# Will this change to a Trainium2 kernel pass its check?

The kernel runs 3 model parts in a row (beit, qwen317, starcoder3) on the 8 cores of one Trainium2 chip. It is written with Tile and Bass and kept as a source tree under src/, which a build step joins into one file. The check builds it, runs it in the instruction-level simulator with the race detector on, and compares the outputs with a reference. The source before the change passes.

## The change

~~~diff
--- a/src/beit/config.py
+++ b/src/beit/config.py
@@ -4,6 +4,6 @@
 EPS = 1e-6
 SCALE = 0.125
 ORDER = (3, 4, 0, 1, 2)
-UNITS = ((3, 1), (4, 1), (0, 3))
-UNIT_OF = (0, 1, 2, 2, 2)
+UNITS = ((3, 1), (4, 1), (0, 2), (2, 1))
+PLACE = ((0, 0), (1, 0), (2, 0), (2, 1), (3, 0))
 
--- a/src/beit/down.py
+++ b/src/beit/down.py
@@ -1,4 +1,4 @@
-from src.beit.config import KH, UNIT_OF
+from src.beit.config import KH, PLACE
 from src.beit.plan import W_DN
 from src.common import groups, parts, stream
 def emit(k, n, g, v, q):
@@ -11,6 +11,6 @@
     groups.tokens(k, [ps[:, 0:512], ps[:, 512:1024]], lambda kt: k["hidT"][:, n % 2, kt, :], lambda kt, h: k["b_wdn"][:, kt, h * 512 : h * 512 + 512], KH)
     sem, value = groups.free(g)
     parts.pack(k, ps, ("mm", g + 1), sem, q)
-    u, at = UNIT_OF[n], max(n - 2, 0) * 128
+    u, at = PLACE[n][0], PLACE[n][1] * 128
     parts.send(k, (sem, value + 2), q, k[f"bs{u}"][:, :, at : at + 128], f"x.s{u}")
 
--- a/src/beit/ln_in.py
+++ b/src/beit/ln_in.py
@@ -32,6 +32,8 @@
     k.pe.wait_ge(k.s["l.act"], i + 1)
     if i >= 2:
         k.pe.wait_ge(k.s["l.ev"], i - 1)
+    if i == 1:
+        k.pe.wait_ge(k.s["l.fold"], 2)
     out = k.ps[3][:].bitcast(BF)[:, (i % 2) * 1024 : (i % 2) * 1024 + 1024]
     for kt in range(KT):
         t = k.pe.transpose(out[:, kt * 128 : kt * 128 + 128], k["xn"][:, i % 2, kt * 128 : kt * 128 + 128], k["ident"][:])
@@ -39,12 +41,9 @@
 def copy_out(k, i):
     out = k.ps[3][:].bitcast(BF)[:, (i % 2) * 1024 : (i % 2) * 1024 + 1024]
     dst = k["hc"][:, i].rearrange("p k t -> p (k t)")
-    if i % 2:
-        k.act.wait_ge(k.s["l.ev"], i)
-        after(k.act.copy(out=dst, in_=out), k.s["l.pe"], i + 1).then_inc(k.s["l.ev"], 1)
-    else:
-        k.dve.wait_ge(k.s["l.ev"], i)
-        after(k.dve.tensor_copy(out=dst, in_=out), k.s["l.pe"], i + 1).then_inc(k.s["l.ev"], 1)
+    eng, copy = (k.act, k.act.copy) if i == 3 else (k.dve, k.dve.tensor_copy)
+    eng.wait_ge(k.s["l.ev"], i)
+    after(copy(out=dst, in_=out), k.s["l.pe"], i + 1).then_inc(k.s["l.ev"], 1)
 def biases(k):
     pe = k.pe
     pe.wait_ge(k.s["c.gT"], 2)
@@ -60,8 +59,8 @@
     k.dve.wait_ge(k.s["l.fold"], 1)
     k.dve.tensor_scalar(out=k["bqs"][:], in0=k.ps[3][:, 512:513], scalar1=SCALE, scalar2=None, op0=ALU.mult)
     k.dve.tensor_copy(out=k["bcol"][:], in_=k.ps[3][:, 512:515]).then_inc(k.s["l.fold"], 1)
-def fold(k, kt, eng):
+def fold(k, kt):
     w, g = k["b_wqkv"][:, kt, :], k["gT"][:, kt : kt + 1]
-    i = k.act.activation(out=w, in_=w, func=ACTF.Copy, scale=g) if eng is k.act else k.pool.tensor_scalar(out=w, in0=w, scalar1=g, scalar2=None, op0=ALU.mult)
+    i = k.dve.tensor_scalar(out=w, in0=w, scalar1=g, scalar2=None, op0=ALU.mult) if kt < KT // 2 else k.act.activation(out=w, in_=w, func=ACTF.Copy, scale=g)
     after(i, k.s["l.fold"], 2).then_inc(k.s["l.fold"], 1)
 
--- a/src/beit/mid.py
+++ b/src/beit/mid.py
@@ -3,10 +3,10 @@
 from src.common.core import ALU
 from src.common.norms import STEPS
 from src.common.order import after
-from src.common.vectors import BLOCKS, gain
+from src.common.vectors import BEIT, gain
 def prepare(k):
     g = k.pool
-    g.wait_ge(k.s["c.vec"], 16 * BLOCKS)
+    g.wait_ge(k.s["c.vec"], 16 * BEIT)
     g.tensor_tensor(out=k["bl"][:], in0=gain(k, "beit_b_o"), in1=gain(k, "beit_ls_a"), op=ALU.mult).then_inc(k.s["o.pl"], 1)
     g.tensor_tensor(out=k["bm"][:], in0=gain(k, "beit_b_down"), in1=gain(k, "beit_ls_m"), op=ALU.mult).then_inc(k.s["o.pl"], 1)
     g.wait_ge(k.s["c.xo"], 128)
--- a/src/beit/oproj.py
+++ b/src/beit/oproj.py
@@ -1,4 +1,4 @@
-from src.beit.config import UNIT_OF
+from src.beit.config import PLACE
 from src.beit.plan import W_O
 from src.beit.scores import READ
 from src.common import parts, stream
@@ -10,6 +10,6 @@
         i = k.pe.matmul(k.ps[2][:, h * 512 : h * 512 + 512], k["mixT"][:, n % 2, :], k["b_wo"][:, h * 512 : h * 512 + 512], start=True, stop=True)
     i.then_inc(k.s["a.op"], 1)
     parts.pack(k, k.ps[2], ("a.op", n + 1), "r2", n)
-    u, at = UNIT_OF[n], max(n - 2, 0) * 128
+    u, at = PLACE[n][0], PLACE[n][1] * 128
     parts.send(k, ("r2", 2 * (READ + n + 1)), n, k[f"bs{u}"][:, :, at : at + 128], f"x.s{u}")
 
--- a/src/beit/plan.py
+++ b/src/beit/plan.py
@@ -13,12 +13,11 @@
 ]
 FFN = [("fc", (128, 2, KT, 128), BF), ("hid", (128, 2, HID), BF), ("hidT", (128, 2, KH, 128), BF)]
 SEMS = ("c.x0", "c.x1", "c.x2", "c.x3", "c.x4", "c.xo", "c.pb", "l.dv", "l.pl", "l.act", "l.pe", "l.ev", "l.fold", "q.pe", "a.sc", "a.mx", "a.av", "a.dv", "a.t1", "a.me", "a.op", "o.pl")
-FAR = tuple(f"x.s{n}" for n in range(3)) + tuple(f"x.g{n}" for n in range(3)) + ("x.y0",)
+FAR = tuple(f"x.s{n}" for n in range(4)) + tuple(f"x.g{n}" for n in range(4)) + ("x.y0",)
 def place(k):
     arena.place(k, WEIGHTS, arena.WA, arena.WB)
-    for n, (_, tiles) in enumerate(UNITS):
-        arena.place(k, [(f"fr{n}", (128, 8, tiles * 128), BF)], arena.AGX + 2 * n * arena.KIB, arena.RSX)
-        arena.place(k, [(f"bs{n}", (128, 8, tiles * 128), BF)], arena.RSX + 2 * n * arena.KIB, arena.PART)
+    for name, at, limit in (("fr", arena.AGX, arena.RSX), ("bs", arena.RSX, arena.PART)):
+        arena.place(k, [(f"{name}{n}", (128, 8, tiles * 128), BF) for n, (_, tiles) in enumerate(UNITS)], at, limit)
     arena.place(k, FIRST + ATTEND, arena.WD, arena.OWN)
     arena.place(k, FFN, arena.LIVE, arena.END)
 def loads(k):
--- a/src/beit/qkv.py
+++ b/src/beit/qkv.py
@@ -16,12 +16,11 @@
     last = TILES - 1 if not odd else TILES - 2
     sel, w = slice(odd, TILES, 2), (TILES - odd + 1) // 2
     src = lambda n: k.ps[n][:, odd * 512 : odd * 512 + w * 128].rearrange("p (i t) -> p i t", t=128)
-    for h in range(2):
-        e = slice(h * DH, h * DH + DH)
-        i = k.act.activation(out=k["qz"][e, h, sel, :], in_=src(0)[e], func=ACTF.Identity, bias=k["bqs"][e, :], scale=SCALE)
-        after(i, k.s["q.pe"], last + 1)
-    i.then_inc(k.s["r0"], 1)
+    i = k.act.activation(out=k["qz"][0:DH, 0, sel, :], in_=src(0)[0:DH], func=ACTF.Identity, bias=k["bqs"][0:DH, :], scale=SCALE)
+    after(i, k.s["q.pe"], last + 1).then_inc(k.s["r0"], 1)
+    i = k.dve.tensor_scalar(out=k["qz"][DH:128, 1, sel, :], in0=src(0)[DH:128], scalar1=SCALE, scalar2=k["bqs"][DH:128, :], op0=ALU.mult, op1=ALU.add)
+    after(i, k.s["q.pe"], last + 1).then_inc(k.s["r0"], 1)
     i = k.dve.tensor_scalar(out=k["kT"][:, sel, :], in0=src(1), scalar1=k["bcol"][:, 1:2], scalar2=None, op0=ALU.add)
-    after(i, k.s["q.pe"], last + 1).then_inc(k.s["r1"], 1)
-    after(k.act.copy(out=k["v"][:, sel, :], in_=src(2)), k.s["q.pe"], last + 1).then_inc(k.s["r2"], 1)
+    after(i, k.s["q.pe"], last + 1).then_inc(k.s["r1"], 2)
+    after(k.act.copy(out=k["v"][:, sel, :], in_=src(2)), k.s["q.pe"], last + 1).then_inc(k.s["r2"], 2)
 
--- a/src/beit/scores.py
+++ b/src/beit/scores.py
@@ -2,7 +2,7 @@
 from src.common.consts import FILLED
 from src.common.core import ACTF, ALU, AX
 from src.common.order import after
-READ = 1
+READ = 2
 def matmul(k, n, head):
     pe, ps, i = k.pe, k.ps[head], ORDER[n]
     pe.wait_ge(k.s[f"r{head}"], 2 * (READ + n))
--- a/src/beit/up.py
+++ b/src/beit/up.py
@@ -1,26 +1,27 @@
-from src.beit.config import HID, KH, KT, UNIT_OF
+from src.beit.config import HID, KH, KT, PLACE
 from src.beit.plan import W_UP
 from src.common import groups, stream, turn, unfold
 from src.common.core import ACTF
 from src.common.order import after
-def emit(k, n, g):
+def emit(k, n, g, w):
     if n >= 2:
         k.dve.wait_ge(k.s["mm"], UP_GROUP[n - 2] + 1)
-    at = max(n - 2, 0) * 128
-    unfold.emit(k, k["fc"][:, n % 2], k[f"fr{UNIT_OF[n]}"][:, :, at : at + 128], KT, f"x.g{UNIT_OF[n]}", 16)
+    (u, place), slot = PLACE[n], n % 2
+    at = place * 128
+    unfold.emit(k, k["fc"][:, slot], k[f"fr{u}"][:, :, at : at + 128], KT, f"x.g{u}", 16)
     groups.begin(k, g)
     out = groups.pair(k, g)[:, 0:HID]
     if n == 0:
         k.pe.wait_ge(k.s["c.row2"], 32)
     groups.add_row(k, out, k["row_beit_b_up"][:])
-    k.pe.wait_ge(k.s["uf"], n + 1)
+    k.pe.wait_ge(k.s["uf"], w + 1)
     before = (lambda kt: [stream.need(k, W_UP[kt // 4 * 2 + c]) for c in range(2)]) if n == 0 else None
-    groups.tokens(k, [out], lambda kt: k["fc"][:, n % 2, kt, :], lambda kt, _: k["b_wup"][:, kt, :], KT, False, before)
+    groups.tokens(k, [out], lambda kt: k["fc"][:, slot, kt, :], lambda kt, _: k["b_wup"][:, kt, :], KT, False, before)
     sem, value = groups.free(g)
     after(k.act.activation(out=k["hid"][:, n % 2, :], in_=out, func=ACTF.Gelu_apprx_tanh), k.s["mm"], g + 1).then_inc(k.s[sem], 2)
 def turn_hidden(k, n, g, v):
     sem, value = groups.free(g)
     k.pe.wait_ge(k.s[sem], value + 2)
     turn.emit(k, v, k["hidT"][:, n % 2].rearrange("p b t -> p (b t)"), k["hid"][:, n % 2, :], KH)
-UP_GROUP = (0, 1, 4, 5, 7)
+UP_GROUP = (0, 2, 4, 5, 16)
 
--- a/src/common/arena.py
+++ b/src/common/arena.py
@@ -2,7 +2,7 @@
 from src.common.core import BF, F32
 KIB = 1024
 CONST = 16512
-WA = CONST + 18 * KIB
+WA = CONST + 17 * KIB
 WB = WA + 24 * KIB
 WC = WB + 24 * KIB
 WD = WC + 12 * KIB
@@ -10,8 +10,8 @@
 AGX = OWN + 15 * KIB
 RSX = AGX + 18 * KIB
 PART = RSX + 16 * KIB
-LIVE = PART + 8 * KIB
-END = CONST + 207 * KIB
+LIVE = PART + 10 * KIB
+END = CONST + 207 * KIB + 512
 def size(shape, dtype):
     n = 4 if dtype == F32 else 2
     for d in shape[1:]:
--- a/src/common/consts.py
+++ b/src/common/consts.py
@@ -4,7 +4,7 @@
 SEMS = ("c.dve", "c.pool")
 TABLE = [
     ("ident", (128, 128), BF), ("anti", (128, 128), BF), ("mask", (128, 128), BF), ("same", (128, 16), F32), ("mean8", (128, 128), F32),
-    ("ones", (1, 512), BF), ("mhalf", (128, 4), F32), ("warm", (128, 512), BF),
+    ("ones", (1, 512), BF), ("mhalf", (128, 4), F32), ("warm", (128, 512), BF), ("tiny", (128, 8), F32),
 ]
 FILLED = 8
 def emit(k):
@@ -23,6 +23,8 @@
     after(v.tensor_reduce(out=k["same"][:], in_=ident, axis=AX.X, op=ALU.add), k.s["c.pool"], 1).then_inc(dv, 1)
     wide = k["same"][:].unsqueeze(1).to_broadcast([128, 8, 16])
     after(v.tensor_scalar(out=k["mean8"][:].rearrange("p (c t) -> p c t", t=16), in0=wide, scalar1=0.125, scalar2=None, op0=ALU.mult), dv, FILLED + 1).then_inc(dv, 1)
+def table(k, func):
+    k.act.activation(out=k["tiny"][:, 0:1], in_=k["mhalf"][:, 0:1], func=func)
 def busy(k, count, out):
     for _ in range(count):
         k.pe.matmul(out, k["warm"][:, 0:128], k["warm"][:], start=True, stop=True, skip_group_check=True)
--- a/src/common/groups.py
+++ b/src/common/groups.py
@@ -1,5 +1,5 @@
 from src.common.order import RING, after
-USED = 6
+USED = 7
 def pair(k, g):
     return k.ps[g % 3]
 def free(g):
--- a/src/common/order.py
+++ b/src/common/order.py
@@ -1,6 +1,6 @@
 GE = "sem-ge"
 RING = ("r0", "r1", "r2")
-PARTS = 4
+PARTS = 5
 SHARED = RING + ("mm", "tp", "tb", "uf", "ow.pe", "ow.dv", "ow.pl") + tuple(f"ls{n}" for n in range(PARTS)) + ("hs0", "hs1")
 def alloc(k, names):
     for n in names:
--- a/src/common/stream.py
+++ b/src/common/stream.py
@@ -2,12 +2,12 @@
 def alloc(k):
     for r in range(RING):
         k.s[f"w{r}"] = k.tc.alloc_semaphore(f"w{r}")
-def issue(k, first, loads):
+def issue(k, first, loads, depth):
     for n, (dst, src, guard) in enumerate(loads):
         load = first + n
         sem = k.s[f"w{load % RING}"]
-        if load >= RING:
-            k.sp.wait_ge(sem, 16 * (load // RING))
+        if load >= depth:
+            k.sp.wait_ge(k.s[f"w{(load - depth) % RING}"], 16 * ((load - depth) // RING + 1))
         for name, value in guard or ():
             k.sp.wait_ge(k.s[name], value)
         k.sp.dma_start(out=dst, in_=src).then_inc(sem, 16)
--- a/src/common/vectors.py
+++ b/src/common/vectors.py
@@ -3,12 +3,12 @@
     ("beit_b_o", 1), ("beit_ls_a", 1), ("beit_g_m", 1), ("beit_b_m", 1), ("beit_b_down", 1), ("beit_ls_m", 1),
     ("qwen317_g_a", 2), ("qwen317_g_m", 2), ("starcoder3_g_m", 3), ("starcoder3_b_m", 3), ("starcoder3_b_down", 3),
 ]
-BLOCKS = sum(h for _, h in VECS)
-WIDTH = 128 * BLOCKS
+WIDTH = 128 * sum(h for _, h in VECS)
+BEIT, LATER = 6, 13
 COLS = ("beit_g_a", "beit_b_a")
 ROWS = [("beit_b_q", 128), ("beit_b_k", 128), ("beit_b_v", 128), ("beit_b_up", 512), ("starcoder3_b_up", 768)]
 TABLE = [("gains", (128, WIDTH), BF), ("gab", (8, 256), BF), ("gT", (128, 8), F32), ("gqk", (128, 256), BF)] + [("row_" + n, (1, w), BF) for n, w in ROWS]
-SEMS = ("c.ga", "c.vec", "c.row", "c.row2", "c.pe", "c.gT", "c.gqk")
+SEMS = ("c.ga", "c.vec", "c.vec2", "c.row", "c.row2", "c.pe", "c.gT", "c.gqk")
 def at(name):
     start = 0
     for n, h in VECS:
@@ -22,13 +22,15 @@
 def load_columns(k, queue):
     for n, name in enumerate(COLS):
         queue.dma_start(out=k["gab"][:, n * 128 : n * 128 + 128], in_=k.ins[name].rearrange("(c j) -> c j", c=8)).then_inc(k.s["c.ga"], 16)
-def load_gains(k, queue):
+def load_gains(k, queue, layer, sem):
     for name, h in VECS:
-        start, _ = at(name)
-        src = k.ins[name].rearrange("(h c j) -> h c j", h=h, c=8)
-        for n in range(h):
-            wide = src[n].unsqueeze(1).to_broadcast([8, 16, 128])
-            queue.dma_start(out=k["gains"][:, start + n * 128 : start + n * 128 + 128], in_=wide).then_inc(k.s["c.vec"], 16)
+        if name.startswith(layer):
+            start, _ = at(name)
+            src = k.ins[name].rearrange("(h c j) -> h c j", h=h, c=8)
+            for n in range(h):
+                wide = src[n].unsqueeze(1).to_broadcast([8, 16, 128])
+                queue.dma_start(out=k["gains"][:, start + n * 128 : start + n * 128 + 128], in_=wide).then_inc(k.s[sem], 16)
+def load_head_gains(k, queue):
     for n, name in enumerate(("qwen317_g_qn", "qwen317_g_kn")):
         wide = k.ins[name].rearrange("(o d) -> o d", o=1).to_broadcast([128, 128])
         queue.dma_start(out=k["gqk"][:, n * 128 : n * 128 + 128], in_=wide).then_inc(k.s["c.gqk"], 16)
--- a/src/qwen317/gate_up.py
+++ b/src/qwen317/gate_up.py
@@ -21,5 +21,5 @@
     sem, value = groups.free(g)
     k.pe.wait_ge(k.s[sem], value + 2)
     turn.emit(k, v, k["qhidT"][:, j, half * 3 : half * 3 + 3, :].rearrange("p b t -> p (b t)"), k["qhid"][:, half, :], 3)
-QKV_GROUP = (8, 9)
+QKV_GROUP = (6, 8)
 
--- a/src/qwen317/ln_in.py
+++ b/src/qwen317/ln_in.py
@@ -1,7 +1,10 @@
 from src.common import exchange, norms
 from src.common.norms import STEPS
+from src.common.vectors import LATER
 from src.qwen317.config import EPS
 def stats(k, j, u):
+    if j == 0:
+        k.dve.wait_ge(k.s["c.vec2"], 16 * LATER)
     norms.rms_stats(k, u, k["y0"][:, 3 + j, :], 128)
 def mean(k, j, u):
     norms.rms_mean(k, u, EPS)
--- a/src/qwen317/plan.py
+++ b/src/qwen317/plan.py
@@ -17,7 +17,7 @@
     arena.place(k, [("q_wg", (128, KT, HID), BF), ("q_wu", (128, KT, HID), BF)], arena.WD, arena.OWN)
     arena.place(k, [("q_wdn", (128, KH, 2048), BF)], arena.WA, arena.WB)
     at = arena.place(k, FFN, arena.LIVE + 8 * arena.KIB, arena.END)
-    arena.place(k, [("qsil", (128, 2, HALF), F32)], at, arena.END)
+    arena.place(k, [("qsil", (128, 2, HALF), BF)], at, arena.END)
     arena.place(k, [("qp", (128, CHUNKS, HEADS, 256), BF)], arena.RSX + 14 * arena.KIB, arena.PART)
     arena.place(k, [(f"qr{j}", (128, 8, 256), BF) for j in range(CHUNKS)], arena.AGX + 10 * arena.KIB, arena.RSX)
     for j, at in ((0, 0), (1, 10)):
--- a/src/schedule.py
+++ b/src/schedule.py
@@ -1,6 +1,7 @@
 from src import setup
 from src.beit import down, ln_in, mid, mix, oproj, out, plan as beit, qkv, scores, up
 from src.common import arena, consts, order, stream, vectors
+from src.common.core import ACTF
 from src.qwen317 import down as q_down, gate_up, ln_in as q_in, mid as q_mid, mix as q_mix, oproj as q_oproj, out as q_out
 from src.qwen317 import plan as qwen, qkv as q_qkv, scores as q_scores, tables
 from src.starcoder3 import down as s_down, ln_in as s_in, out as s_out, plan as star, up as s_up
@@ -27,10 +28,10 @@
     k.pool.sem_inc(k.s["d." + name], 1)
 def body(k):
     first = setup.first_loads(k)
+    first = stream.issue(k, first, beit.loads(k)[4:] + qwen.loads(k), 4)
     setup.later_loads(k)
-    first = stream.issue(k, first, beit.loads(k)[4:] + qwen.loads(k))
-    first = stream.issue(k, first, qwen.loads_ffn(k, {0: [("a.op", 5), ("x.g1", 16)], 6: [("x.q1", 16)], 24: [("mm", 17), ("x.qf1", 16)]}))
-    stream.issue(k, first, star.loads(k, {0: [("mm", 20)], 18: [("mm", 26)]}))
+    first = stream.issue(k, first, qwen.loads_ffn(k, {0: [("a.op", 5)], 24: [("mm", 20)]}), 2)
+    stream.issue(k, first, star.loads(k, {0: [("mm", 20)], 18: [("mm", 26)]}), 4)
     consts.emit(k)
     beit_qkv(k)
     mid.prepare(k)
@@ -41,33 +42,34 @@
     qwen_ffn(k)
     star_layer(k)
     collected(k, "y2c1", "x.y2c1", 3)
-    for name, count in [("ys", 15), ("hs0", SENDS[0]), ("hs1", SENDS[1])] + [(f"ls{n}", 6) for n in range(4)]:
+    for name, count in [("ys", 15), ("hs0", SENDS[0]), ("hs1", SENDS[1])] + [(f"ls{n}", 24 // 5 + (n < 24 % 5)) for n in range(5)]:
         k.pool.wait_ge(k.s[name], 16 * count)
-SENDS = (5, 4)
+SENDS = (5, 5)
 def beit_qkv(k):
     k.pe.wait_ge(k.s["c.dve"], 1)
-    consts.busy(k, 12, k.ps[2][:, 512:1024])
+    consts.busy(k, 22, k.ps[2][:, 512:1024])
     vectors.columns(k)
-    ln_in.stats(k, 0)
+    consts.means(k)
+    for i in range(2):
+        ln_in.stats(k, i)
+        ln_in.normalize(k, i)
     ln_in.biases(k)
-    ln_in.stats(k, 1)
-    for i in range(2):
-        ln_in.normalize(k, i)
-        for kt in range(2):
-            ln_in.fold(k, 4 * i + 2 * kt, k.act)
-            ln_in.fold(k, 4 * i + 2 * kt + 1, k.pool)
+    for kt in range(8):
+        ln_in.fold(k, kt)
     ln_in.turn(k, 0)
     ln_in.copy_out(k, 0)
     ln_in.turn(k, 1)
     ln_in.copy_out(k, 1)
-    qkv.matmul(k, 0)
     for i in range(2, 5):
         ln_in.stats(k, i)
         ln_in.normalize(k, i)
+        qkv.matmul(k, i - 2)
         ln_in.turn(k, i)
-        ln_in.copy_out(k, i)
-        qkv.matmul(k, i - 1)
-    consts.means(k)
+        if i == 2:
+            ln_in.copy_out(k, 2)
+    ln_in.copy_out(k, 3)
+    ln_in.copy_out(k, 4)
+    qkv.matmul(k, 3)
     qkv.copy_out(k, 1)
     qkv.matmul(k, 4)
     qkv.copy_out(k, 0)
@@ -82,85 +84,94 @@
             mix.flip(k, n - 1)
         if n < 4:
             scores.soft(k, n + 1, 0)
+        if n == 3:
+            mid.mean(k, 0, 0)
         mix.turn_head(k, n, 0)
-        if n == 3:
-            mid.total(k, 0, 0)
-        if n == 4:
-            mid.gather(k, 0, 0, 0)
         if n:
             oproj.emit(k, n - 1)
+        if n == 4:
+            mid.mean(k, 1, 1)
         mix.turn_head(k, n, 1)
         if n < 4:
             scores.matmul(k, n + 1, 1)
             scores.soft(k, n + 1, 1)
+        if n == 2:
+            mid.total(k, 0, 0)
         if n == 3:
-            mid.mean(k, 0, 0)
-        if n == 4:
+            mid.gather(k, 0, 0, 0)
+        mix.emit(k, n)
+        if n == 3:
             mid.total(k, 1, 1)
-        mix.emit(k, n)
-    mid.mean(k, 1, 1)
+    consts.table(k, ACTF.Gelu_apprx_tanh)
+    mid.gather(k, 1, 1, 0)
+def beit_ffn(k):
+    up.emit(k, 0, 0, 0)
     mix.flip(k, 4)
     oproj.emit(k, 4)
-    mid.gather(k, 1, 1, 0)
-def beit_ffn(k):
+    up.turn_hidden(k, 0, 0, 10)
     mid.total(k, 2, 2)
-    up.emit(k, 0, 0)
+    down.emit(k, 0, 1, 10, 5)
+    up.emit(k, 1, 2, 1)
     mid.mean(k, 2, 2)
-    up.emit(k, 1, 1)
+    up.turn_hidden(k, 1, 2, 11)
     mid.gather(k, 2, 2, 1)
-    up.turn_hidden(k, 0, 0, 10)
-    down.emit(k, 0, 2, 10, 5)
-    up.turn_hidden(k, 1, 1, 11)
     down.emit(k, 1, 3, 11, 6)
-    up.emit(k, 2, 4)
-    up.emit(k, 3, 5)
     hand_over(k, 0, 3)
-    up.turn_hidden(k, 2, 4, 12)
     q_in.mean(k, 0, 3)
-    down.emit(k, 2, 6, 12, 7)
+    up.emit(k, 2, 4, 2)
     q_in.gather(k, 0, 3, 1)
     hand_over(k, 1, 4)
-    up.turn_hidden(k, 3, 5, 13)
-    up.emit(k, 4, 7)
+    up.emit(k, 3, 5, 3)
     q_in.mean(k, 1, 4)
+    up.turn_hidden(k, 2, 4, 12)
 def hand_over(k, j, u):
     out.total(k, j, u, True)
     out.collect(k, j, u)
     q_in.stats(k, j, u)
 def qwen_attention(k):
-    q_qkv.matmul(k, 0, 8, 5)
+    q_qkv.matmul(k, 0, 6, 4)
     q_in.gather(k, 1, 4, 2)
-    q_qkv.rotate(k, 0, 8)
+    q_qkv.rotate(k, 0, 6)
+    down.emit(k, 2, 7, 12, 7)
     q_qkv.scale(k, 0)
-    up.turn_hidden(k, 4, 7, 14)
-    q_qkv.matmul(k, 1, 9, 6)
-    q_qkv.turn_rows(k, 0, 15)
-    q_scores.matmul(k, 0, 10, 15)
-    q_qkv.rotate(k, 1, 9)
-    q_scores.exp(k, 0, 10)
-    down.emit(k, 3, 11, 13, 8)
-    q_mix.divide(k, 0, 10)
+    up.turn_hidden(k, 3, 5, 13)
+    q_qkv.turn_rows(k, 0, 14)
+    q_qkv.matmul(k, 1, 8, 5)
+    q_scores.matmul(k, 0, 9, 14)
+    q_qkv.rotate(k, 1, 8)
+    q_scores.exp(k, 0, 9)
+    mid.total(k, 3, 5)
+    q_mix.divide(k, 0, 9)
+    q_mix.emit(k, 0, 15, 10)
     q_qkv.scale(k, 1)
-    q_mix.emit(k, 0, 16, 12)
-    q_qkv.turn_rows(k, 1, 17)
-    q_scores.matmul(k, 1, 13, 17)
+    q_oproj.emit(k, 0, 0, 10, 11, 8)
+    mid.mean(k, 3, 5)
+    q_oproj.emit(k, 0, 1, 10, 12, 9)
+    q_qkv.turn_rows(k, 1, 16)
+    q_scores.matmul(k, 1, 13, 16)
     q_scores.exp(k, 1, 13)
-    q_oproj.emit(k, 0, 0, 12, 14, 9)
-    q_oproj.emit(k, 0, 1, 12, 15, 10)
+    mid.gather(k, 3, 5, 2)
+    down.emit(k, 3, 14, 13, 10)
     q_mix.divide(k, 1, 13)
-    down.emit(k, 4, 16, 14, 11)
-    q_mix.emit(k, 1, 18, 17)
-    q_oproj.emit(k, 1, 0, 17, 18, 12)
-    q_oproj.emit(k, 1, 1, 17, 19, 13)
-    for j, (u, sends) in enumerate(((5, 2), (6, 3))):
-        q_mid.total(k, j, u)
-        q_mid.mean(k, j, u)
-        q_mid.gather(k, j, u, sends)
+    q_mix.emit(k, 1, 17, 15)
+    up.emit(k, 4, 16, 6)
+    q_oproj.emit(k, 1, 0, 15, 17, 11)
+    q_oproj.emit(k, 1, 1, 15, 18, 12)
+    consts.table(k, ACTF.Silu)
+    q_mid.total(k, 0, 6)
+    q_mid.mean(k, 0, 6)
+    up.turn_hidden(k, 4, 16, 18)
+    q_mid.gather(k, 0, 6, 3)
+    down.emit(k, 4, 19, 18, 13)
+    gate_up.rows(k, 0)
+    q_mid.total(k, 1, 7)
+    q_mid.mean(k, 1, 7)
+    q_mid.gather(k, 1, 7, 3)
 def qwen_ffn(k):
-    gate_up.rows(k, 0)
     gate_up.emit(k, 0, 0, 20, 7)
-    out.total(k, 2, 7, False)
-    out.collect(k, 2, 7)
+    for n in (2, 3):
+        out.total(k, n, n + 6, False)
+        out.collect(k, n, n + 6)
     gate_up.emit(k, 0, 1, 21, 7)
     gate_up.rows(k, 1)
     gate_up.turn_hidden(k, 0, 0, 20, 19)
@@ -170,36 +181,36 @@
     q_down.emit(k, 0, 1, 24, 20, 15)
     gate_up.turn_hidden(k, 1, 0, 22, 21)
     gate_up.emit(k, 1, 1, 25, 8)
-    q_out.total(k, 0, 8)
-    q_out.collect(k, 0, 8)
-    s_in.stats(k, 0, 8)
+    q_out.total(k, 0, 10)
+    q_out.collect(k, 0, 10)
+    s_in.stats(k, 0, 10)
     gate_up.turn_hidden(k, 1, 1, 25, 22)
     collected(k, "y0", "x.y0", 5)
-    s_in.mean(k, 0, 8)
+    s_in.mean(k, 0, 10)
     q_down.emit(k, 1, 0, 26, 22, 16)
-    s_in.gather(k, 0, 8, 4)
+    s_in.gather(k, 0, 10, 4)
     q_down.emit(k, 1, 1, 27, 22, 17)
 def star_layer(k):
     s_up.rows(k, 0)
     s_up.emit(k, 0, 28, 9)
-    q_out.total(k, 1, 9)
-    q_out.collect(k, 1, 9)
-    s_in.stats(k, 1, 9)
+    q_out.total(k, 1, 11)
+    q_out.collect(k, 1, 11)
+    s_in.stats(k, 1, 11)
     s_up.turn_hidden(k, 0, 0, 28, 23)
-    s_in.mean(k, 1, 9)
+    s_in.mean(k, 1, 11)
     s_up.turn_hidden(k, 0, 1, 28, 24)
-    s_in.gather(k, 1, 9, 3)
+    s_in.gather(k, 1, 11, 4)
     s_down.emit(k, 0, 0, 29, 24, 18)
     s_down.emit(k, 0, 1, 30, 24, 19)
     s_down.emit(k, 0, 2, 31, 24, 20)
     s_up.rows(k, 1)
     s_up.emit(k, 1, 32, 10)
     collected(k, "y1", "x.y1", 4)
-    s_out.emit(k, 0, 10)
+    s_out.emit(k, 0, 12)
     s_up.turn_hidden(k, 1, 0, 32, 25)
     s_up.turn_hidden(k, 1, 1, 32, 26)
     for h in range(3):
         s_down.emit(k, 1, h, 33 + h, 26, 21 + h)
     collected(k, "y2c0", "x.y2c0", 3)
-    s_out.emit(k, 1, 11)
+    s_out.emit(k, 1, 13)
 
--- a/src/setup.py
+++ b/src/setup.py
@@ -23,17 +23,21 @@
     vectors.load_rows(k, k.act, QKV_ROWS, "c.row")
     ln_in.load(k, k.sp, (0, 1))
     weights = beit.loads(k)
-    first = stream.issue(k, 0, weights[0:3])
+    first = stream.issue(k, 0, weights[0:3], 6)
     ln_in.load(k, k.sp, (2, 3, 4))
     row = k.ins["beit_pos_bias"]
     for head in range(2):
         src = bass.AP(tensor=row, offset=head * 1279, ap=[[1, 128], [1, 1152]])
         k.sp.dma_start(out=k["pb"][:, head, :], in_=src).then_inc(k.s["c.pb"], 16)
-    return stream.issue(k, first, weights[3:4])
-def later_loads(k):
-    vectors.load_gains(k, k.sp)
+    first = stream.issue(k, first, weights[3:4], 6)
+    vectors.load_gains(k, k.sp, "beit", "c.vec")
     ln_in.load_owned(k, k.sp)
     vectors.load_rows(k, k.sp, [n for n, _ in vectors.ROWS if n not in QKV_ROWS], "c.row2")
+    return first
+def later_loads(k):
+    vectors.load_head_gains(k, k.sp)
     tables.load(k, k.sp)
+    for layer in ("qwen317", "starcoder3"):
+        vectors.load_gains(k, k.sp, layer, "c.vec2")
 QKV_ROWS = ("beit_b_q", "beit_b_k", "beit_b_v")
 
~~~

## Review

The diff rewrites turn, copy_out and fold in src/beit/ln_in.py: it adds a wait for l.fold 2 at i == 1, moves copies between engines and splits the folds between dve and act. Which instructions increment l.act, l.ev, l.fold and l.pe in this file, and which columns of ps[3] does each one touch?

~~~text
$ cat -n src/beit/ln_in.py | sed -n '1,70p'
1	import concourse.bass as bass
2	from src.beit.config import EPS, KT, SCALE, TILES
3	from src.beit.plan import W_QKV
4	from src.common import stream
5	from src.common.core import ACTF, ALU, BF
6	from src.common.order import after
7	def load(k, queue, tiles):
8	    for i in tiles:
9	        queue.dma_start(out=k["x"][:, i, :], in_=k.ins["beit_x"][i * 128 : i * 128 + 128, :]).then_inc(k.s[f"c.x{i}"], 16)
10	def load_owned(k, queue):
11	    pid = queue.partition_id()
12	    x = k.ins["beit_x"].rearrange("(i t) (c j) -> c t i j", i=TILES, c=8)
13	    for c in range(8):
14	        queue.dma_start(out=k["xo"][c * 16 : c * 16 + 16, :, :], in_=x[c, bass.ds(pid * 16, 16), :, :]).then_inc(k.s["c.xo"], 16)
15	def stats(k, i):
16	    v, g, dv, pl, d = k.dve, k.pool, k.s["l.dv"], k.s["l.pl"], 4 * i
17	    st = k["st12"][:, i % 2, :]
18	    for n in range(2):
19	        after(v.bn_stats(out=st[:, n * 6 : n * 6 + 6], in_=k["x"][:, i, n * 512 : n * 512 + 512]), k.s[f"c.x{i}"], 16).then_inc(dv, 1)
20	    after(v.bn_aggr(out=k["mv2"][:, i, :], in_=st), dv, d + 2).then_inc(dv, 1)
21	    after(v.tensor_scalar(out=k["ve1"][:, i : i + 1], in0=k["mv2"][:, i, 1:2], scalar1=EPS, scalar2=None, op0=ALU.add), dv, d + 3).then_inc(dv, 1)
22	    nm, rs = k["nm1"][:, i : i + 1], k["rs1"][:, i : i + 1]
23	    after(g.tensor_scalar(out=nm, in0=k["mv2"][:, i, 0:1], scalar1=-1.0, scalar2=None, op0=ALU.mult), dv, d + 3).then_inc(pl, 1)
24	    after(g.tensor_tensor(out=rs, in0=k["ve1"][:, i : i + 1], in1=k["mhalf"][:, 0:1], op=ALU.pow), dv, d + 4).then_inc(pl, 1)
25	    after(g.tensor_tensor(out=nm, in0=nm, in1=rs, op=ALU.mult), pl, 3 * i + 2).then_inc(pl, 1)
26	def normalize(k, i):
27	    if i >= 2:
28	        k.act.wait_ge(k.s["l.pe"], i - 1)
29	    a = k.act.activation(out=k["xn"][:, i % 2, :], in_=k["x"][:, i, :], func=ACTF.Identity, bias=k["nm1"][:, i : i + 1], scale=k["rs1"][:, i : i + 1])
30	    after(a, k.s["l.pl"], 3 * i + 3).then_inc(k.s["l.act"], 1)
31	def turn(k, i):
32	    k.pe.wait_ge(k.s["l.act"], i + 1)
33	    if i >= 2:
34	        k.pe.wait_ge(k.s["l.ev"], i - 1)
35	    out = k.ps[3][:].bitcast(BF)[:, (i % 2) * 1024 : (i % 2) * 1024 + 1024]
36	    for kt in range(KT):
37	        t = k.pe.transpose(out[:, kt * 128 : kt * 128 + 128], k["xn"][:, i % 2, kt * 128 : kt * 128 + 128], k["ident"][:])
38	    t.then_inc(k.s["l.pe"], 1)
39	def copy_out(k, i):
40	    out = k.ps[3][:].bitcast(BF)[:, (i % 2) * 1024 : (i % 2) * 1024 + 1024]
41	    dst = k["hc"][:, i].rearrange("p k t -> p (k t)")
42	    if i % 2:
43	        k.act.wait_ge(k.s["l.ev"], i)
44	        after(k.act.copy(out=dst, in_=out), k.s["l.pe"], i + 1).then_inc(k.s["l.ev"], 1)
45	    else:
46	        k.dve.wait_ge(k.s["l.ev"], i)
47	        after(k.dve.tensor_copy(out=dst, in_=out), k.s["l.pe"], i + 1).then_inc(k.s["l.ev"], 1)
48	def biases(k):
49	    pe = k.pe
50	    pe.wait_ge(k.s["c.gT"], 2)
51	    for load in W_QKV:
52	        stream.need(k, load)
53	    pe.wait_ge(k.s["c.row"], 48)
54	    for n, row in enumerate(("row_beit_b_q", "row_beit_b_k", "row_beit_b_v")):
55	        out = k.ps[3][:, 512 + n : 513 + n]
56	        for kt in range(KT):
57	            pe.matmul(out, k["b_wqkv"][:, kt, n * 128 : n * 128 + 128], k["bT"][:, kt : kt + 1], start=kt == 0, stop=False, skip_group_check=True)
58	        i = pe.matmul(out, k[row][:], k["ones"][:, 0:1], start=False, stop=True, skip_group_check=True)
59	    i.then_inc(k.s["l.fold"], 1)
60	    k.dve.wait_ge(k.s["l.fold"], 1)
61	    k.dve.tensor_scalar(out=k["bqs"][:], in0=k.ps[3][:, 512:513], scalar1=SCALE, scalar2=None, op0=ALU.mult)
62	    k.dve.tensor_copy(out=k["bcol"][:], in_=k.ps[3][:, 512:515]).then_inc(k.s["l.fold"], 1)
63	def fold(k, kt, eng):
64	    w, g = k["b_wqkv"][:, kt, :], k["gT"][:, kt : kt + 1]
65	    i = k.act.activation(out=w, in_=w, func=ACTF.Copy, scale=g) if eng is k.act else k.pool.tensor_scalar(out=w, in0=w, scalar1=g, scalar2=None, op0=ALU.mult)
66	    after(i, k.s["l.fold"], 2).then_inc(k.s["l.fold"], 1)
~~~

src/beit/ln_in.py lines 26 to 66 showed it: turn(1) writes ps[3] columns 1024 to 2047 as BF, the bank of the bias columns 512 to 514; l.fold gets PE, DVE, then fold increments; l.act, l.ev and l.pe have one increment per tile. From the hunk in src/common/arena.py: in which region and with which limit are the tiles of src/starcoder3/plan.py and src/qwen317/plan.py placed?

~~~text
$ grep -rnE 'arena\.(place|[A-Z])|^(WEIGHTS|FIRST|ATTEND|FFN|WA|WB|WC|WD|OWN|AGX|RSX|PART|LIVE|END|CONST)\b|def place|assert|raise' src
src/starcoder3/plan.py:5:def place(k):
src/starcoder3/plan.py:6:    arena.place(k, [("s_wup", (128, KT, HID), BF)], arena.WB, arena.WD)
src/starcoder3/plan.py:7:    arena.place(k, [("s_wdn", (128, 6, 3072), BF)], arena.WD, arena.OWN)
src/starcoder3/plan.py:8:    arena.place(k, [(f"sr{j}", (128, 8, 384), BF) for j in range(CHUNKS)], arena.AGX, arena.RSX)
src/starcoder3/plan.py:9:    arena.place(k, [(f"ss{j}", (128, 8, 384), BF) for j in range(CHUNKS)], arena.RSX + 4 * arena.KIB, arena.PART)
src/starcoder3/plan.py:10:    arena.place(k, [(f"sc{j}", (128, KT, 128), BF) for j in range(CHUNKS)], arena.LIVE, arena.LIVE + 12 * arena.KIB)
src/starcoder3/plan.py:11:    arena.place(k, [(f"y2g{j}", (128, D), BF) for j in range(CHUNKS)], arena.LIVE, arena.LIVE + 12 * arena.KIB)
src/starcoder3/plan.py:12:    arena.place(k, [("y2", (128, CHUNKS, 384), BF), ("shid", (128, CHUNKS, 2, 384), BF)], arena.WA, arena.WB)
src/qwen317/plan.py:6:ATTEND = [
src/qwen317/plan.py:11:FFN = [("qc0", (128, KT, 128), BF), ("qc1", (128, KT, 128), BF), ("qhid", (128, 2, HALF), BF), ("qhidT", (128, 2, KH, 128), BF)]
src/qwen317/plan.py:14:def place(k):
src/qwen317/plan.py:15:    arena.place(k, ATTEND, arena.WC, arena.WD)
src/qwen317/plan.py:16:    arena.place(k, [("q_wqkv", (128, KT, 512), BF), ("q_wo", (128, HEADS, 2048), BF)], arena.WB, arena.WC)
src/qwen317/plan.py:17:    arena.place(k, [("q_wg", (128, KT, HID), BF), ("q_wu", (128, KT, HID), BF)], arena.WD, arena.OWN)
src/qwen317/plan.py:18:    arena.place(k, [("q_wdn", (128, KH, 2048), BF)], arena.WA, arena.WB)
src/qwen317/plan.py:19:    at = arena.place(k, FFN, arena.LIVE + 8 * arena.KIB, arena.END)
src/qwen317/plan.py:20:    arena.place(k, [("qsil", (128, 2, HALF), F32)], at, arena.END)
src/qwen317/plan.py:21:    arena.place(k, [("qp", (128, CHUNKS, HEADS, 256), BF)], arena.RSX + 14 * arena.KIB, arena.PART)
src/qwen317/plan.py:22:    arena.place(k, [(f"qr{j}", (128, 8, 256), BF) for j in range(CHUNKS)], arena.AGX + 10 * arena.KIB, arena.RSX)
src/qwen317/plan.py:24:        arena.place(k, [(f"qs{j}", (128, 8, 256), BF)], arena.RSX + at * arena.KIB, arena.PART)
src/common/arena.py:4:CONST = 16512
src/common/arena.py:5:WA = CONST + 18 * KIB
src/common/arena.py:6:WB = WA + 24 * KIB
src/common/arena.py:7:WC = WB + 24 * KIB
src/common/arena.py:8:WD = WC + 12 * KIB
src/common/arena.py:9:OWN = WD + 48 * KIB
src/common/arena.py:10:AGX = OWN + 15 * KIB
src/common/arena.py:11:RSX = AGX + 18 * KIB
src/common/arena.py:12:PART = RSX + 16 * KIB
src/common/arena.py:13:LIVE = PART + 8 * KIB
src/common/arena.py:14:END = CONST + 207 * KIB
src/common/arena.py:20:def place(k, table, at, limit):
src/common/arena.py:24:        assert at <= limit, (name, at, limit)
src/common/vectors.py:18:    raise KeyError(name)
src/beit/plan.py:4:WEIGHTS = [("b_wqkv", (128, KT, 384), BF), ("b_wo", (128, 1024), BF), ("b_wup", (128, KT, HID), BF), ("b_wdn", (128, KH, 1024), BF)]
src/beit/plan.py:6:FIRST = [
src/beit/plan.py:10:ATTEND = [
src/beit/plan.py:14:FFN = [("fc", (128, 2, KT, 128), BF), ("hid", (128, 2, HID), BF), ("hidT", (128, 2, KH, 128), BF)]
src/beit/plan.py:17:def place(k):
src/beit/plan.py:18:    arena.place(k, WEIGHTS, arena.WA, arena.WB)
(50 lines in all)
~~~

The grep placed the qs tiles between RSX and PART, the range in which the hunk of src/beit/plan.py places bs0 to bs3, q_wg and q_wu from WD to OWN, and q_wdn from WA to WB; its list stopped inside src/beit/plan.py. Following the diff hunk for that file: which beit tiles lie in WA to WB, in WD to OWN and in LIVE?

~~~text
$ cat -n src/beit/plan.py | sed -n '1,60p'
1	from src.beit.config import HEADS, HID, KH, KT, T, TILES, UNITS
2	from src.common import arena, stream
3	from src.common.core import BF, F32
4	WEIGHTS = [("b_wqkv", (128, KT, 384), BF), ("b_wo", (128, 1024), BF), ("b_wup", (128, KT, HID), BF), ("b_wdn", (128, KH, 1024), BF)]
5	OWNED = [("xo", (128, TILES, 128), BF), ("xb", (128, TILES, 128), F32), ("y0", (128, TILES, 128), BF), ("bl", (128, 128), F32), ("bm", (128, 128), F32)]
6	FIRST = [
7	    ("x", (128, TILES, 1024), BF), ("xn", (128, 2, 1024), BF), ("hc", (128, TILES, KT, 128), BF), ("st12", (128, 2, 12), F32), ("mv2", (128, TILES, 2), F32),
8	    ("ve1", (128, TILES), F32), ("rs1", (128, TILES), F32), ("nm1", (128, TILES), F32), ("bT", (128, 8), BF), ("bcol", (128, 3), F32), ("bqs", (128, 1), F32),
9	]
10	ATTEND = [
11	    ("v", (128, TILES, 128), BF), ("qz", (128, HEADS, TILES, 128), BF), ("kT", (128, TILES, 128), BF), ("pb", (128, HEADS, 1152), BF), ("pt", (128, HEADS, T), BF),
12	    ("psum", (128, 2, HEADS), F32), ("rcp", (128, 2, HEADS), F32), ("mixn", (128, 2, 128), BF), ("mixT", (128, 2, 128), BF), ("nmax", (128, 2, HEADS), F32), ("p", (128, 2, HEADS, T), BF),
13	]
14	FFN = [("fc", (128, 2, KT, 128), BF), ("hid", (128, 2, HID), BF), ("hidT", (128, 2, KH, 128), BF)]
15	SEMS = ("c.x0", "c.x1", "c.x2", "c.x3", "c.x4", "c.xo", "c.pb", "l.dv", "l.pl", "l.act", "l.pe", "l.ev", "l.fold", "q.pe", "a.sc", "a.mx", "a.av", "a.dv", "a.t1", "a.me", "a.op", "o.pl")
16	FAR = tuple(f"x.s{n}" for n in range(3)) + tuple(f"x.g{n}" for n in range(3)) + ("x.y0",)
17	def place(k):
18	    arena.place(k, WEIGHTS, arena.WA, arena.WB)
19	    for n, (_, tiles) in enumerate(UNITS):
20	        arena.place(k, [(f"fr{n}", (128, 8, tiles * 128), BF)], arena.AGX + 2 * n * arena.KIB, arena.RSX)
21	        arena.place(k, [(f"bs{n}", (128, 8, tiles * 128), BF)], arena.RSX + 2 * n * arena.KIB, arena.PART)
22	    arena.place(k, FIRST + ATTEND, arena.WD, arena.OWN)
23	    arena.place(k, FFN, arena.LIVE, arena.END)
24	def loads(k):
25	    i, out = k.ins, []
26	    for n, name in enumerate(("q", "k", "v")):
27	        out.append((k["b_wqkv"][:, :, n * 128 : n * 128 + 128], i["beit_w_" + name].rearrange("(k p) n -> p k n", p=128), None))
28	    out.append((k["b_wo"][:], i["beit_w_o"][:, :], None))
29	    up, down = i["beit_w_up"].rearrange("(k p) n -> p k n", p=128), i["beit_w_down"].rearrange("(k p) n -> p k n", p=128)
30	    return out + stream.blocks(k["b_wup"], up, KT, 4, HID) + stream.blocks(k["b_wdn"], down, KH, KH, 1024)
31	W_QKV, W_O, W_UP, W_DN, W_END = range(0, 3), 3, range(4, 8), range(8, 12), 12
~~~

The same grep printed the arena.place lines of src/qwen317/plan.py but not the loads. src/schedule.py in the diff drops the guards x.g1, x.q1 and x.qf1 and moves mm 17 to mm 20 there. Which load does each guard number 0, 6 and 24 stand in front of, and which region does that load write?

~~~text
$ cat -n src/qwen317/plan.py | sed -n '1,60p'
1	from src.common import arena, stream
2	from src.common.core import BF, F32
3	from src.qwen317.config import CHUNKS, D, HALF, HEADS, HID, KH, KT
4	TABLES = [("cos", (128, CHUNKS, 64), BF), ("sin", (128, CHUNKS, 64), BF), ("rot1", (128, CHUNKS, 384), BF), ("rot2", (128, CHUNKS, 384), BF)]
5	OWNED = [("qx2", (128, CHUNKS, 256), F32), ("y1", (128, CHUNKS, 256), BF)]
6	ATTEND = [
7	    ("qraw", (128, CHUNKS, 512), BF), ("qa", (128, CHUNKS, 384), BF), ("qb", (128, CHUNKS, 384), BF), ("qrow", (128, CHUNKS, 384), BF), ("qkT", (128, CHUNKS, 3, 128), BF),
8	    ("qpt", (128, 512), BF), ("qmixT", (128, 2, 256), BF),
9	    ("qsq", (128, 3, 128), BF), ("qsum", (128, CHUNKS, 2), F32), ("qrc", (128, CHUNKS, 2), F32), ("qss", (128, CHUNKS, 4), F32), ("qrs", (128, CHUNKS, 4), F32), ("qsc", (128, CHUNKS, 2), F32), ("qnm", (128, CHUNKS, 2), F32), ("qbi", (128, CHUNKS, 2), F32),
10	]
11	FFN = [("qc0", (128, KT, 128), BF), ("qc1", (128, KT, 128), BF), ("qhid", (128, 2, HALF), BF), ("qhidT", (128, 2, KH, 128), BF)]
12	SEMS = ("n.cs", "n.rot", "n.act", "n.dv", "n.pl", "n.ex", "n.pn")
13	FAR = ("x.q0", "x.q1", "x.qs0", "x.qs1", "x.qf0", "x.qf1", "x.y1")
14	def place(k):
15	    arena.place(k, ATTEND, arena.WC, arena.WD)
16	    arena.place(k, [("q_wqkv", (128, KT, 512), BF), ("q_wo", (128, HEADS, 2048), BF)], arena.WB, arena.WC)
17	    arena.place(k, [("q_wg", (128, KT, HID), BF), ("q_wu", (128, KT, HID), BF)], arena.WD, arena.OWN)
18	    arena.place(k, [("q_wdn", (128, KH, 2048), BF)], arena.WA, arena.WB)
19	    at = arena.place(k, FFN, arena.LIVE + 8 * arena.KIB, arena.END)
20	    arena.place(k, [("qsil", (128, 2, HALF), F32)], at, arena.END)
21	    arena.place(k, [("qp", (128, CHUNKS, HEADS, 256), BF)], arena.RSX + 14 * arena.KIB, arena.PART)
22	    arena.place(k, [(f"qr{j}", (128, 8, 256), BF) for j in range(CHUNKS)], arena.AGX + 10 * arena.KIB, arena.RSX)
23	    for j, at in ((0, 0), (1, 10)):
24	        arena.place(k, [(f"qs{j}", (128, 8, 256), BF)], arena.RSX + at * arena.KIB, arena.PART)
25	def loads(k):
26	    out = []
27	    for name, w, at, step in (("q", 256, 0, 4), ("k", 128, 256, 8), ("v", 128, 384, 8)):
28	        out += stream.blocks(k["q_wqkv"][:, :, at : at + w], weight(k, name), KT, step, w)
29	    return out + stream.blocks(k["q_wo"], weight(k, "o"), HEADS, HEADS, D, 512)
30	def loads_ffn(k, guards):
31	    gate, up = (stream.blocks(k[dst], weight(k, name), KT, 4, HID) for dst, name in (("q_wg", "gate"), ("q_wu", "up")))
32	    both = [x for n in range(0, len(gate), 3) for x in gate[n : n + 3] + up[n : n + 3]]
33	    return stream.guarded(both + stream.blocks(k["q_wdn"], weight(k, "down"), KH, KH, D), guards)
34	def weight(k, name):
35	    return k.ins["qwen317_w_" + name].rearrange("(k p) n -> p k n", p=128)
36	W_QKV, W_O, W_GU, W_DN, W_END = range(12, 20), range(20, 24), range(24, 48), range(48, 56), 56
~~~

b_wqkv, b_wo, b_wup and b_wdn lie in WA to WB and FIRST with ATTEND in WD to OWN, and loads_ffn guard 0 stands before the q_wg and q_wu loads, guard 24 before q_wdn. The schedule hunk shows a.op 5 and mm 20 now decide these. In src/schedule.py, in which order did stats, biases and the folds stand before the change, and what does collected place on pool?

~~~text
$ cat -n src/schedule.py | sed -n '10,89p'
10	        setup.place(k)
11	        setup.semaphores(k)
12	        done = {}
13	        with k.tc.tile_critical(name="stack", done=done):
14	            body(k)
15	            order.finish(k, k.s["d.end"])
16	            for name in ("y0", "y1"):
17	                done[(k.s["d." + name], 1)] = [k.dram[name][:, :]]
18	            for j in range(2):
19	                done[(k.s[f"d.y2c{j}"], 1)] = [k[f"y2g{j}"][:]]
20	            done[(k.s["d.end"], 5)] = [t[:] for name, t in k.t.items() if not name.startswith("y2g")] + [p[:] for p in k.ps]
21	        for n, name in enumerate(("y0", "y1")):
22	            nc.sync.dma_start(out=k.outs[n][:, :], in_=k.dram[name][:, :], max_dma_last_dim=2048)
23	        for j in range(2):
24	            nc.sync.dma_start(out=k.outs[2][j * 128 : j * 128 + 128, :], in_=k[f"y2g{j}"][:])
25	def collected(k, name, far, pieces):
26	    k.pool.wait_ge(k.s[far], 16 * pieces)
27	    k.pool.sem_inc(k.s["d." + name], 1)
28	def body(k):
29	    first = setup.first_loads(k)
30	    setup.later_loads(k)
31	    first = stream.issue(k, first, beit.loads(k)[4:] + qwen.loads(k))
32	    first = stream.issue(k, first, qwen.loads_ffn(k, {0: [("a.op", 5), ("x.g1", 16)], 6: [("x.q1", 16)], 24: [("mm", 17), ("x.qf1", 16)]}))
33	    stream.issue(k, first, star.loads(k, {0: [("mm", 20)], 18: [("mm", 26)]}))
34	    consts.emit(k)
35	    beit_qkv(k)
36	    mid.prepare(k)
37	    tables.emit(k)
38	    beit_attention(k)
39	    beit_ffn(k)
40	    qwen_attention(k)
41	    qwen_ffn(k)
42	    star_layer(k)
43	    collected(k, "y2c1", "x.y2c1", 3)
44	    for name, count in [("ys", 15), ("hs0", SENDS[0]), ("hs1", SENDS[1])] + [(f"ls{n}", 6) for n in range(4)]:
45	        k.pool.wait_ge(k.s[name], 16 * count)
46	SENDS = (5, 4)
47	def beit_qkv(k):
48	    k.pe.wait_ge(k.s["c.dve"], 1)
49	    consts.busy(k, 12, k.ps[2][:, 512:1024])
50	    vectors.columns(k)
51	    ln_in.stats(k, 0)
52	    ln_in.biases(k)
53	    ln_in.stats(k, 1)
54	    for i in range(2):
55	        ln_in.normalize(k, i)
56	        for kt in range(2):
57	            ln_in.fold(k, 4 * i + 2 * kt, k.act)
58	            ln_in.fold(k, 4 * i + 2 * kt + 1, k.pool)
59	    ln_in.turn(k, 0)
60	    ln_in.copy_out(k, 0)
61	    ln_in.turn(k, 1)
62	    ln_in.copy_out(k, 1)
63	    qkv.matmul(k, 0)
64	    for i in range(2, 5):
65	        ln_in.stats(k, i)
66	        ln_in.normalize(k, i)
67	        ln_in.turn(k, i)
68	        ln_in.copy_out(k, i)
69	        qkv.matmul(k, i - 1)
70	    consts.means(k)
71	    qkv.copy_out(k, 1)
72	    qkv.matmul(k, 4)
73	    qkv.copy_out(k, 0)
74	def beit_attention(k):
75	    for head in range(2):
76	        scores.matmul(k, 0, head)
77	        scores.soft(k, 0, head)
78	    for n in range(5):
79	        if n < 4:
80	            scores.matmul(k, n + 1, 0)
81	        if n:
82	            mix.flip(k, n - 1)
83	        if n < 4:
84	            scores.soft(k, n + 1, 0)
85	        mix.turn_head(k, n, 0)
86	        if n == 3:
87	            mid.total(k, 0, 0)
88	        if n == 4:
89	            mid.gather(k, 0, 0, 0)
~~~

Old schedule lines 25 to 89 showed collected waiting on pool and sem_inc on pool, and stats, biases, folds in their earlier order. The diff now emits up.emit(k, 0, 0, 0) before mix.flip(k, 4) and oproj.emit(k, 4). Which PSUM tensors and columns do emit and flip in src/beit/mix.py use, and on which semaphores do they and turn_head wait?

~~~text
$ cat -n src/beit/mix.py | sed -n '1,60p'
1	from src.beit.config import DH, HEADS, TILES
2	from src.beit.scores import READ, done
3	from src.common import turn
4	from src.common.core import ACTF, ALU, BF
5	from src.common.order import after
6	def turn_head(k, n, head):
7	    k.pe.wait_ge(k.s[f"r{head}"], done(n))
8	    turn.transposes(k, 2 * n + head, k["p"][:, n % 2, head, :], TILES)
9	    turn.copy_out(k, 2 * n + head, k["pt"][:, head, :], TILES, act=head == 1)
10	def emit(k, n):
11	    pe, v, dv = k.pe, k.dve, k.s["a.dv"]
12	    pe.wait_ge(k.s["r2"], 2 * (READ + n))
13	    for head in range(HEADS):
14	        pe.wait_ge(k.s["tb"], 2 * n + head + 1)
15	        e = slice(head * DH, head * DH + DH)
16	        for r in range(TILES):
17	            i = pe.matmul(k.ps[2][:, e], k["pt"][:, head, r * 128 : r * 128 + 128], k["v"][:, r, e], start=r == 0, stop=r == TILES - 1, skip_group_check=True)
18	    i.then_inc(k.s["a.av"], 1)
19	    v.wait_ge(k.s["r0"], done(n))
20	    after(v.reciprocal(out=k["rcp"][:, n % 2, :], in_=k["psum"][:, n % 2, :]), k.s["r1"], done(n)).then_inc(dv, 1)
21	    v.wait_ge(k.s["a.av"], n + 1)
22	    wide = k["rcp"][:, n % 2, :].unsqueeze(2).to_broadcast([128, HEADS, DH])
23	    out, ps = (t.rearrange("p (h d) -> p h d", h=HEADS) for t in (k["mixn"][:, n % 2, :], k.ps[2][:, 0:128]))
24	    after(v.tensor_tensor(out=out, in0=ps, in1=wide, op=ALU.mult), dv, 2 * n + 1).then_inc(dv, 1)
25	def flip(k, n):
26	    k.pe.wait_ge(k.s["a.dv"], 2 * n + 2)
27	    out = k.ps[2][:].bitcast(BF)[:, 512:640]
28	    k.pe.transpose(out, k["mixn"][:, n % 2, :], k["ident"][:]).then_inc(k.s["a.t1"], 1)
29	    i = k.act.activation(out=k["mixT"][:, n % 2, :], in_=out, func=ACTF.Identity, bias=k["bcol"][:, 2:3], scale=1.0)
30	    after(i, k.s["a.t1"], n + 1).then_inc(k.s["a.me"], 1)
~~~

The hunks in order.py, groups.py, qkv.py and scores.py change READ, USED, PARTS and the increments of the ring semaphores. Which lines of src/common/groups.py increment or wait for r0 to r2 and mm, and with which formula for each value?

~~~text
$ grep -rnE . src/common/groups.py
1:from src.common.order import RING, after
2:USED = 6
3:def pair(k, g):
4:    return k.ps[g % 3]
5:def free(g):
6:    return RING[g % 3], 2 * (USED + g // 3)
7:def begin(k, g):
8:    sem, value = free(g)
9:    k.pe.wait_ge(k.s[sem], value)
10:def tokens(k, outs, lhs, rhs, kt, first=True, before=None):
11:    for i in range(kt):
12:        if before:
13:            before(i)
14:        for n, out in enumerate(outs):
15:            last = k.pe.matmul(out, lhs(i), rhs(i, n), start=first and i == 0, stop=i == kt - 1)
16:    last.then_inc(k.s["mm"], 1)
17:def add_row(k, out, row):
18:    k.pe.matmul(out, k["ones"][:, 0:128], row, start=True, stop=False)
~~~

Parts are packed into slots named by PARTS, and the change raises PARTS to 5 and sends down(2) as part 7 after qwen work began. On which engine do parts.pack and parts.send run, which slot does sequence number q choose, and which wait frees a slot before it is packed again?

~~~text
$ grep -rnE . src/common/parts.py
1:from src.common import exchange
2:from src.common.core import BF
3:from src.common.order import PARTS, after
4:TABLE = [("part", (128, PARTS, 1024), BF)]
5:def pack(k, ps, ready, release, q):
6:    for eng, copy, a in ((k.act, k.act.copy, 0), (k.dve, k.dve.tensor_copy, 512)):
7:        if q >= PARTS:
8:            eng.wait_ge(k.s[f"ls{q % PARTS}"], 16 * (q // PARTS))
9:        i = copy(out=k["part"][:, q % PARTS, a : a + 512], in_=ps[:, a : a + 512])
10:        after(i, k.s[ready[0]], ready[1]).then_inc(k.s[release], 1)
11:def send(k, filled, q, slots, recv):
12:    k.pool.wait_ge(k.s[filled[0]], filled[1])
13:    exchange.scatter(k, slots, k["part"][:, q % PARTS, :], recv, f"ls{q % PARTS}")
~~~

src/beit/mix.py showed flip and emit on ps[2], the hunk of src/beit/oproj.py showed its matmul there too, groups.py the ring g % 3 with wait 2 * (USED + g // 3), and parts.py slot q % PARTS with ls waits; tp and hs were not shown there. The unit argument of mid and out now reaches index 3. Which lines of src/beit/mid.py use u, UNITS or a tile count?

~~~text
$ grep -rnE '\bu\b|UNIT|[^a-z]tiles|def (total|mean|gather|collect|matmul|soft|done)|l\.fold|q\.pe|x\.[sgy]|r\{head\}|o\.pl' src/beit
src/beit/down.py:1:from src.beit.config import KH, UNIT_OF
src/beit/down.py:14:    u, at = UNIT_OF[n], max(n - 2, 0) * 128
src/beit/down.py:15:    parts.send(k, (sem, value + 2), q, k[f"bs{u}"][:, :, at : at + 128], f"x.s{u}")
src/beit/mix.py:7:    k.pe.wait_ge(k.s[f"r{head}"], done(n))
src/beit/config.py:7:UNITS = ((3, 1), (4, 1), (0, 3))
src/beit/config.py:8:UNIT_OF = (0, 1, 2, 2, 2)
src/beit/plan.py:1:from src.beit.config import HEADS, HID, KH, KT, T, TILES, UNITS
src/beit/plan.py:15:SEMS = ("c.x0", "c.x1", "c.x2", "c.x3", "c.x4", "c.xo", "c.pb", "l.dv", "l.pl", "l.act", "l.pe", "l.ev", "l.fold", "q.pe", "a.sc", "a.mx", "a.av", "a.dv", "a.t1", "a.me", "a.op", "o.pl")
src/beit/plan.py:16:FAR = tuple(f"x.s{n}" for n in range(3)) + tuple(f"x.g{n}" for n in range(3)) + ("x.y0",)
src/beit/plan.py:19:    for n, (_, tiles) in enumerate(UNITS):
src/beit/plan.py:20:        arena.place(k, [(f"fr{n}", (128, 8, tiles * 128), BF)], arena.AGX + 2 * n * arena.KIB, arena.RSX)
src/beit/plan.py:21:        arena.place(k, [(f"bs{n}", (128, 8, tiles * 128), BF)], arena.RSX + 2 * n * arena.KIB, arena.PART)
src/beit/ln_in.py:7:def load(k, queue, tiles):
src/beit/ln_in.py:8:    for i in tiles:
src/beit/ln_in.py:59:    i.then_inc(k.s["l.fold"], 1)
src/beit/ln_in.py:60:    k.dve.wait_ge(k.s["l.fold"], 1)
src/beit/ln_in.py:62:    k.dve.tensor_copy(out=k["bcol"][:], in_=k.ps[3][:, 512:515]).then_inc(k.s["l.fold"], 1)
src/beit/ln_in.py:66:    after(i, k.s["l.fold"], 2).then_inc(k.s["l.fold"], 1)
src/beit/mid.py:1:from src.beit.config import EPS, UNITS
src/beit/mid.py:10:    g.tensor_tensor(out=k["bl"][:], in0=gain(k, "beit_b_o"), in1=gain(k, "beit_ls_a"), op=ALU.mult).then_inc(k.s["o.pl"], 1)
src/beit/mid.py:11:    g.tensor_tensor(out=k["bm"][:], in0=gain(k, "beit_b_down"), in1=gain(k, "beit_ls_m"), op=ALU.mult).then_inc(k.s["o.pl"], 1)
src/beit/mid.py:13:    g.wait_ge(k.s["o.pl"], 2)
src/beit/mid.py:14:    g.tensor_tensor(out=k["xb"][:], in0=k["xo"][:], in1=wide(k["bl"], 5), op=ALU.add).then_inc(k.s["o.pl"], 1)
src/beit/mid.py:15:def wide(t, tiles):
src/beit/mid.py:16:    return t[:].unsqueeze(1).to_broadcast([128, tiles, 128])
src/beit/mid.py:17:def tiles_of(k, name, n):
src/beit/mid.py:18:    first, tiles = UNITS[n]
src/beit/mid.py:19:    return k[name][:, first : first + tiles, :]
src/beit/mid.py:20:def total(k, n, u):
src/beit/mid.py:21:    v, dv, x2, tiles = k.dve, k.s["ow.dv"], tiles_of(k, "xb", n), UNITS[n][1]
src/beit/mid.py:22:    w = 128 * tiles
src/beit/mid.py:23:    norms.total(k, u, k[f"bs{n}"], w, f"x.s{n}", tiles)
src/beit/mid.py:25:        v.wait_ge(k.s["o.pl"], 3)
src/beit/mid.py:26:    tmp, ps = (t.rearrange("p (i j) -> p i j", i=tiles) for t in (k["tmp"][:, 0:w], k.ps[3][:, 512 : 512 + w]))
src/beit/mid.py:27:    ls = gain(k, "beit_ls_a").unsqueeze(1).to_broadcast([128, tiles, 128])
src/beit/mid.py:28:    after(v.tensor_tensor(out=tmp, in0=ps, in1=ls, op=ALU.mult), k.s["ow.pe"], 3 * u + 1).then_inc(dv, 1)
src/beit/mid.py:29:    after(v.tensor_tensor(out=x2, in0=tmp, in1=x2, op=ALU.add), dv, STEPS * u + 1).then_inc(dv, 1)
src/beit/mid.py:30:    norms.ln_stats(k, u, rows(x2), (0,))
src/beit/mid.py:32:    return [x[:, i, :] for i in range(x.shape[1])]
src/beit/mid.py:33:def mean(k, n, u):
(82 lines in all)
~~~

The grep printed src/beit/mid.py taking first tile and count from UNITS[n], with DVE reading ps[3] from column 512 after ow.pe 3 * u + 1 and then adding into xb after ow.dv STEPS * u + 1. The unit argument u now runs to 13 and its calls are reordered. In src/common/norms.py, which tiles, widths, PSUM columns and semaphore values depend on u, and is any of them sized for fewer units?

~~~text
$ cat -n src/common/norms.py | sed -n '1,80p'
1	from src.common import arena
2	from src.common.core import ALU, BF, CORES, F32
3	from src.common.order import after
4	from src.common.vectors import gain
5	STEPS = 12
6	TABLE = [("st6", (128, 3, 18), F32), ("mv", (128, 3, 2), F32), ("sq", (128, 3), F32), ("ms", (128, 6), F32), ("mm", (128, 6), F32), ("ve", (128, 3), F32),
7	         ("rstd", (128, 3), F32), ("xa", (128, 384), F32), ("rows", (128, 384), BF), ("tmp", (128, 384), F32), ("hs", (128, 2, 384), BF)]
8	STATS = 384
9	def total(k, u, slots, w, recv, pieces, steps=1):
10	    k.pe.wait_ge(k.s["ow.dv"], STEPS * u)
11	    k.pe.wait_ge(k.s[recv], 16 * pieces)
12	    for r in range(CORES):
13	        i = k.pe.matmul(arena.own_bank(k, 0, w), k["ident"][:], slots[:, r, :], start=r == 0, stop=r == CORES - 1)
14	    i.then_inc(k.s["ow.pe"], steps)
15	def ln_stats(k, u, rows, blocks):
16	    v, dv, d, n = k.dve, k.s["ow.dv"], STEPS * u, len(rows)
17	    for r, x in enumerate(rows):
18	        for at, h in enumerate(blocks):
19	            i = after(v.bn_stats(out=k["st6"][:, r, at * 6 : at * 6 + 6], in_=x[:, h * 128 : h * 128 + 128]), dv, d + 2)
20	    i.then_inc(dv, 1)
21	    for r in range(n):
22	        i = after(v.bn_aggr(out=k["mv"][:, r, :], in_=k["st6"][:, r, 0 : 6 * len(blocks)]), dv, d + 3)
23	    i.then_inc(dv, 1)
24	    mean, var = k["mv"][:, 0:n, 0], k["mv"][:, 0:n, 1]
25	    after(v.tensor_tensor(out=k["sq"][:, 0:n], in0=mean, in1=mean, op=ALU.mult), dv, d + 4).then_inc(dv, 1)
26	    v.tensor_copy(out=k["ms"][:, 0:n], in_=mean)
27	    after(v.tensor_tensor(out=k["ms"][:, n : 2 * n], in0=k["sq"][:, 0:n], in1=var, op=ALU.add), dv, d + 5).then_inc(dv, 1)
28	def ln_mean(k, u, n, eps):
29	    v, dv, d = k.dve, k.s["ow.dv"], STEPS * u
30	    ps, mm = arena.own_bank(k, STATS, STATS + 2 * n), k["mm"]
31	    k.pe.wait_ge(dv, d + 6)
32	    k.pe.matmul(ps, k["mean8"][:], k["ms"][:, 0 : 2 * n], start=True, stop=True).then_inc(k.s["ow.pe"], 1)
33	    after(v.tensor_copy(out=mm[:, 0 : 2 * n], in_=ps), k.s["ow.pe"], 3 * u + 2).then_inc(dv, 1)
34	    after(v.tensor_tensor(out=k["sq"][:, 0:n], in0=mm[:, 0:n], in1=mm[:, 0:n], op=ALU.mult), dv, d + 7).then_inc(dv, 1)
35	    i = v.scalar_tensor_tensor(out=k["ve"][:, 0:n], in0=mm[:, n : 2 * n], scalar=eps, in1=k["sq"][:, 0:n], op0=ALU.add, op1=ALU.subtract)
36	    after(i, dv, d + 8).then_inc(dv, 1)
37	    power(k, u, n)
38	def power(k, u, n):
39	    i = k.pool.tensor_tensor(out=k["rstd"][:, 0:n], in0=k["ve"][:, 0:n], in1=k["mhalf"][:, 0:n], op=ALU.pow)
40	    after(i, k.s["ow.dv"], STEPS * u + 9).then_inc(k.s["ow.pl"], 1)
41	def ln_rows(k, u, rows, blocks, g, b):
42	    v, dv, w = k.dve, k.s["ow.dv"], 128 * len(blocks)
43	    for r, x in enumerate(rows):
44	        for at, h in enumerate(blocks):
45	            c = slice(at * 128, at * 128 + 128)
46	            i = v.scalar_tensor_tensor(out=k["xa"][:, r * w + at * 128 : r * w + at * 128 + 128], in0=x[:, h * 128 : h * 128 + 128], scalar=k["mm"][:, r : r + 1],
47	                                       in1=gain(k, g)[:, c], op0=ALU.subtract, op1=ALU.mult)
48	    i.then_inc(dv, 1)
49	    v.wait_ge(k.s["ow.pl"], u + 1)
50	    for r in range(len(rows)):
51	        c = slice(r * w, r * w + w)
52	        i = v.scalar_tensor_tensor(out=k["rows"][:, c], in0=k["xa"][:, c], scalar=k["rstd"][:, r : r + 1], in1=gain(k, b), op0=ALU.mult, op1=ALU.add)
53	        after(i, dv, STEPS * u + 10)
54	    i.then_inc(dv, 1)
55	def rms_stats(k, u, x, w):
56	    i = k.dve.scalar_tensor_tensor(out=k["tmp"][:, 0:w], in0=x, scalar=1.0 / w, in1=x, op0=ALU.mult, op1=ALU.mult, accum_out=k["ms"][:, 0:1])
57	    after(i, k.s["ow.dv"], STEPS * u + 2).then_inc(k.s["ow.dv"], 4)
58	def rms_mean(k, u, eps):
59	    ps = arena.own_bank(k, STATS, STATS + 1)
60	    k.pe.wait_ge(k.s["ow.dv"], STEPS * u + 6)
61	    k.pe.matmul(ps, k["mean8"][:], k["ms"][:, 0:1], start=True, stop=True).then_inc(k.s["ow.pe"], 1)
62	    i = k.dve.tensor_scalar(out=k["ve"][:, 0:1], in0=ps, scalar1=eps, scalar2=None, op0=ALU.add)
63	    after(i, k.s["ow.pe"], 3 * u + 2).then_inc(k.s["ow.dv"], 3)
64	    power(k, u, 1)
65	def rms_rows(k, u, x, blocks, g):
66	    k.dve.wait_ge(k.s["ow.pl"], u + 1)
67	    for at, h in enumerate(blocks):
68	        c = slice(at * 128, at * 128 + 128)
69	        i = k.dve.scalar_tensor_tensor(out=k["rows"][:, c], in0=x[:, h * 128 : h * 128 + 128], scalar=k["rstd"][:, 0:1], in1=gain(k, g)[:, c], op0=ALU.mult, op1=ALU.mult)
70	    i.then_inc(k.s["ow.dv"], 2)
71	def flip(k, u, blocks, sends):
72	    w = blocks * 128
73	    k.pe.wait_ge(k.s["ow.dv"], STEPS * u + 11)
74	    for h in range(blocks):
75	        i = k.pe.transpose(arena.own_rows(k, h * 128, h * 128 + 128), k["rows"][:, h * 128 : h * 128 + 128], k["ident"][:])
76	    i.then_inc(k.s["ow.pe"], 1)
77	    if sends:
78	        k.dve.wait_ge(k.s[f"hs{u % 2}"], 16 * sends)
79	    after(k.dve.tensor_copy(out=k["hs"][:, u % 2, 0:w], in_=arena.own_rows(k, 0, w)), k.s["ow.pe"], 3 * u + 3).then_inc(k.s["ow.dv"], 1)
80	    return k["hs"][:, u % 2, 0:w]
~~~

src/common/norms.py showed all u values as counts (STEPS * u, 3 * u, u + 1), none as a tile index except u % 2, and one u must finish before the next; the new order in the diff keeps u ascending. q_qkv.scale 1 now follows q_mix.emit 0. Which n. semaphore values do the functions in src/qwen317 wait for, and do any depend on that order?

~~~text
$ grep -rnE '"n\.(act|dv|pl|ex|pn|rot|cs)"|^def (matmul|rotate|scale|turn_rows|exp|divide|emit)' src/qwen317
src/qwen317/down.py:4:def emit(k, j, h, g, v, q):
src/qwen317/mix.py:5:def divide(k, j, gs):
src/qwen317/mix.py:6:    v, pn, n = k.dve, k.s["n.pn"], 128 * (j + 1)
src/qwen317/mix.py:12:def emit(k, j, v, g):
src/qwen317/mix.py:14:    pe.wait_ge(k.s["n.pn"], 3 * j + 3)
src/qwen317/tables.py:5:        queue.dma_start(out=k[name][:], in_=k.ins["qwen317_" + name].rearrange("(c p) d -> p c d", p=128)).then_inc(k.s["n.cs"], 16)
src/qwen317/tables.py:6:def emit(k):
src/qwen317/tables.py:7:    g, rot = k.pool, k.s["n.rot"]
src/qwen317/tables.py:8:    g.wait_ge(k.s["n.cs"], 32)
src/qwen317/plan.py:12:SEMS = ("n.cs", "n.rot", "n.act", "n.dv", "n.pl", "n.ex", "n.pn")
src/qwen317/scores.py:5:def matmul(k, j, g, v):
src/qwen317/scores.py:16:    after(k.dve.tensor_reduce(out=k["qnm"][:, j, :], in_=s, axis=AX.X, op=ALU.max, negate=True), k.s["mm"], g + 1).then_inc(k.s["n.ex"], 1)
src/qwen317/scores.py:17:    after(k.dve.tensor_tensor(out=k["qbi"][:, j, :], in0=k["qnm"][:, j, :], in1=k["qsc"][:, j, :], op=ALU.mult), k.s["n.ex"], 2 * j + 1).then_inc(k.s["n.ex"], 1)
src/qwen317/scores.py:18:def exp(k, j, g):
src/qwen317/scores.py:24:        after(i, k.s["n.ex"], 2 * j + 2).then_inc(k.s[sem], 1)
src/qwen317/qkv.py:7:def matmul(k, j, g, w):
src/qwen317/qkv.py:15:def rotate(k, j, g):
src/qwen317/qkv.py:16:    v, p, dv, pl, act = k.dve, k.pool, k.s["n.dv"], k.s["n.pl"], k.s["n.act"]
src/qwen317/qkv.py:25:        v.wait_ge(k.s["n.rot"], 18)
src/qwen317/qkv.py:35:def scale(k, j):
src/qwen317/qkv.py:36:    v, dv, d0 = k.dve, k.s["n.dv"], DV * j
src/qwen317/qkv.py:37:    v.wait_ge(k.s["n.pl"], j + 1)
src/qwen317/qkv.py:41:def turn_rows(k, j, v):
src/qwen317/qkv.py:42:    k.pe.wait_ge(k.s["n.dv"], DV * j + 6)
src/qwen317/gate_up.py:9:def emit(k, j, half, g, w):
src/qwen317/oproj.py:4:def emit(k, j, h, gm, g, q):
~~~

The grep showed n.pn counted by 3 * j, n.ex by 2 * j and n.dv by DV * j in mix, scores and qkv, so those values do not depend on whether scale 1 or emit 0 comes first. In src/beit, which l.fold, l.ev and q.pe values does qkv.py wait for, what does done in scores.py count, and what do the lines of out.py wait for and collect?

~~~text
$ grep -rnE 'qkv\.py|wait_ge\(k\.s\["(l\.|q\.pe|c\.dve|ys|a\.me|a\.op)|"q\.pe"|r\{head\}|def done|READ \+|norms\.total|ys|x\.y0|FILLED|out_ps|slice\(odd|\[odd|odd \*|k\["y0"\]|dram|i % 2 \* 512|// 2|"pb"|fold' src/beit
src/beit/mix.py:7:    k.pe.wait_ge(k.s[f"r{head}"], done(n))
src/beit/mix.py:12:    pe.wait_ge(k.s["r2"], 2 * (READ + n))
src/beit/plan.py:11:    ("v", (128, TILES, 128), BF), ("qz", (128, HEADS, TILES, 128), BF), ("kT", (128, TILES, 128), BF), ("pb", (128, HEADS, 1152), BF), ("pt", (128, HEADS, T), BF),
src/beit/plan.py:15:SEMS = ("c.x0", "c.x1", "c.x2", "c.x3", "c.x4", "c.xo", "c.pb", "l.dv", "l.pl", "l.act", "l.pe", "l.ev", "l.fold", "q.pe", "a.sc", "a.mx", "a.av", "a.dv", "a.t1", "a.me", "a.op", "o.pl")
src/beit/plan.py:16:FAR = tuple(f"x.s{n}" for n in range(3)) + tuple(f"x.g{n}" for n in range(3)) + ("x.y0",)
src/beit/ln_in.py:28:        k.act.wait_ge(k.s["l.pe"], i - 1)
src/beit/ln_in.py:32:    k.pe.wait_ge(k.s["l.act"], i + 1)
src/beit/ln_in.py:34:        k.pe.wait_ge(k.s["l.ev"], i - 1)
src/beit/ln_in.py:43:        k.act.wait_ge(k.s["l.ev"], i)
src/beit/ln_in.py:46:        k.dve.wait_ge(k.s["l.ev"], i)
src/beit/ln_in.py:59:    i.then_inc(k.s["l.fold"], 1)
src/beit/ln_in.py:60:    k.dve.wait_ge(k.s["l.fold"], 1)
src/beit/ln_in.py:62:    k.dve.tensor_copy(out=k["bcol"][:], in_=k.ps[3][:, 512:515]).then_inc(k.s["l.fold"], 1)
src/beit/ln_in.py:63:def fold(k, kt, eng):
src/beit/ln_in.py:66:    after(i, k.s["l.fold"], 2).then_inc(k.s["l.fold"], 1)
src/beit/mid.py:23:    norms.total(k, u, k[f"bs{n}"], w, f"x.s{n}", tiles)
src/beit/up.py:3:from src.common import groups, stream, turn, unfold
src/beit/up.py:10:    unfold.emit(k, k["fc"][:, n % 2], k[f"fr{UNIT_OF[n]}"][:, :, at : at + 128], KT, f"x.g{UNIT_OF[n]}", 16)
src/beit/scores.py:2:from src.common.consts import FILLED
src/beit/scores.py:8:    pe.wait_ge(k.s[f"r{head}"], 2 * (READ + n))
src/beit/scores.py:14:        pe.wait_ge(k.s["c.dve"], FILLED)
src/beit/scores.py:15:    at, keys = 512 - 128 * i, k["kT"][:].rearrange("p i t -> p (i t)")
src/beit/scores.py:17:        pe.matmul(ps[:, a:b], k["qz"][:, head, i, :], keys[:, a:b], start=True, stop=False)
src/beit/scores.py:18:        last = pe.matmul(ps[:, a:b], k["anti"][:], k["pb"][:, head, at + a : at + b], start=False, stop=True)
src/beit/scores.py:24:    after(i, k.s["a.mx"], s + 1).then_inc(k.s[f"r{head}"], 2)
src/beit/scores.py:25:def done(n):
src/beit/scores.py:26:    return 2 * (READ + n + 1)
src/beit/qkv.py:5:    pe, c = k.pe, slice(i % 2 * 512 + i // 2 * 128, i % 2 * 512 + i // 2 * 128 + 128)
src/beit/qkv.py:6:    pe.wait_ge(k.s["l.ev"], i + 1)
src/beit/qkv.py:8:        pe.wait_ge(k.s["l.fold"], 2 + KT)
src/beit/qkv.py:14:    t.then_inc(k.s["q.pe"], 1)
src/beit/qkv.py:17:    sel, w = slice(odd, TILES, 2), (TILES - odd + 1) // 2
src/beit/qkv.py:18:    src = lambda n: k.ps[n][:, odd * 512 : odd * 512 + w * 128].rearrange("p (i t) -> p i t", t=128)
src/beit/qkv.py:22:        after(i, k.s["q.pe"], last + 1)
src/beit/qkv.py:25:    after(i, k.s["q.pe"], last + 1).then_inc(k.s["r1"], 1)
src/beit/qkv.py:26:    after(k.act.copy(out=k["v"][:, sel, :], in_=src(2)), k.s["q.pe"], last + 1).then_inc(k.s["r2"], 1)
src/beit/out.py:11:    norms.total(k, u, k[f"bs{n}"], w, f"x.s{n}", 2 * tiles, 1 if norm else 3)
src/beit/out.py:25:        exchange.collect(k, k.dram["y0"][i * 128 : i * 128 + 128, :], k["y0"][:, i, :], "x.y0", "ys")
src/beit/oproj.py:8:    k.pe.wait_ge(k.s["a.me"], n + 1)
src/beit/oproj.py:14:    parts.send(k, ("r2", 2 * (READ + n + 1)), n, k[f"bs{u}"][:, :, at : at + 128], f"x.s{u}")
~~~

The grep showed that qkv.py waits l.ev i + 1 and l.fold 2 + KT, scores.py done is 2 * (READ + n + 1), and out.py asks for 2 * tiles pieces and collects per tile. The lines of scores.py between 8 and 14, exchange.py and the consumers of qsil stay unread. Does the changed kernel pass the check with these points weighed as open?

## Verdict

1. ps[3] bank of the bias: biases writes columns 512 to 514, turn(1) writes BF columns 1024 to 2047. The fold on act before normalize(1) ordered them; the change moves it later and adds l.fold 2 in turn(1), reached after the bcol copy of ln_in.py line 62. Closed.
2. Folds: after l.fold 2 on both engines; qkv.py line 8 waits 2 + KT. Closed.
3. hc copies: l.ev is chained by wait i; turn(i) waits i - 1. Closed.
4. Ring: two increments per qkv copy_out and two copies give 4 = 2 * READ; five more uses give 14 = 2 * USED. Whether scores.py lines 9 to 13 wait for kT by READ is open, likely so.
5. Loads: a.op 5 follows the mixT reads before q_wg and q_wu overwrite WD to OWN; mm 20 follows down(4), group 19, before q_wdn overwrites WA to WB. Closed by plan.py of both layers.
6. Parts: five slots of 2 KiB fill the 10 KiB; parts.py waits ls by q // PARTS. Closed.
7. Units: mid.py takes counts from UNITS, out.py line 11 asks for 2 * tiles; norms.py counts by ascending u, which the new order keeps. Closed.
8. The n.pn, n.ex and n.dv counts depend on j, so the qwen reorder is safe there.
9. Open, small: exchange.py, qsil in BF, the larger END. The heaviest risk, step 1, comes out ordered.

Forecast: passes.

## The check

~~~text
tile_stack_beit_qwen317_starcoder3.py: 44 modules, 1277 lines
Relative error of output 0 in the simulator: 3.380e-03
Relative error of output 1 in the simulator: 4.868e-03
Relative error of output 2 in the simulator: 5.451e-03
1 passed
~~~

## What the pass rests on

The check passed with relative errors of 3.380e-03, 4.868e-03 and 5.451e-03. The wait on l.fold 2 in turn(1), printed in the hunk of src/beit/ln_in.py, carried step 1. Without it, does the check still find the DVE reads of the bias columns ordered before the PE transposes of turn(1)?

In turn(1) the PE waits for l.fold 2, which the DVE copy into bcol raises after it has read ps[3] columns 512 to 514. The transposes of turn(1) overwrite BF columns 1024 to 2047 of ps[3], a range that takes in those bytes. In the changed order stats(1) comes before biases and normalize(1) no longer follows a fold on act, so l.act 2 says nothing of the DVE reads. Without the wait the PE write and the DVE reads of ps[3] columns 512 to 514 have no order, and the race detector should report them.

~~~diff
--- a/src/beit/ln_in.py
+++ b/src/beit/ln_in.py
@@ -32,8 +32,6 @@
     k.pe.wait_ge(k.s["l.act"], i + 1)
     if i >= 2:
         k.pe.wait_ge(k.s["l.ev"], i - 1)
-    if i == 1:
-        k.pe.wait_ge(k.s["l.fold"], 2)
     out = k.ps[3][:].bitcast(BF)[:, (i % 2) * 1024 : (i % 2) * 1024 + 1024]
     for kt in range(KT):
         t = k.pe.transpose(out[:, kt * 128 : kt * 128 + 128], k["xn"][:, i % 2, kt * 128 : kt * 128 + 128], k["ident"][:])
~~~

Data race: the race detector should report a RaceCondition on ps[3] between a PE transpose of turn(1) and a DVE read in biases, lines 61 or 62 before the change; the build itself should succeed.

~~~text
tile_stack_beit_qwen317_starcoder3.py: 44 modules, 1275 lines
E   concourse.bass_interp.WorkerRaceCondition: Worker process crashed during simulation: 1 (exit code 1), 2 (exit code 1), 3 (exit code 1), 4 (exit code 1), 5 (exit code 1), 6 (exit code 1), 7 (exit code 1), 8 (exit code 1)
E   Worker 1 raised bass_rust.PsumBankConflict: PSUM bank conflict (core 0): PE WRITE(pair3) and the earlier DVE READ(pair3) both use PSUM bank 7, partitions 0-31, and nothing orders them: the earlier instruction is DVE instruction #22 and engine PE is only synchronized with DVE instructions through #20. Two engines may not access one 2048-byte PSUM bank within the same 32-partition quadrant at the same time, reads included and whether or not their bytes overlap (here partitions 0-127 on DVE and 0-127 on PE): the bank is one single-ported RAM per partition and the hardware does not arbitrate. On trn2 the NEFF runs to completion and NRT reports TRAINIUM_NC_ERROR_TYPE_PSUM_COLLISION (NRT_EXEC_COMPLETED_WITH_ERR, code 1004), a colliding read can return corrupted data and a colliding Activation or DVE write is mostly dropped; measured for every pairing of a PE write, an Activation read or write and a DVE read or write in one block, clean across quadrants and across banks. Order the two with a semaphore wait, or put them on different banks. (neuron-cc's scheduler fences such pairs, in a p
E   Prior Instruction I-534 : DVE TensorCopy out=[dt.float32@timed_kernel/bcol_156_set:[[3, 128], [1, 3]]] in=[dt.float32@pair3_set+512:[[1024, 128], [1, 3]]]  update:S[l_fold]++1 layer=timed_kernel
E   Current Instruction I-555 :  PE Matmult wait:S[l_act]>=2 out=[dt.bfloat16@pair3_set+1024:[[2048, 128], [1, 128]]] in=[dt.bfloat16@timed_kernel/ident_94_set:[[128, 128], [1, 128]], dt.bfloat16@timed_kernel/xn_148_set+1024:[[2048, 128], [1, 128]]] start_tensor_calc=True stop_tensor_calc=True is_transpose=True tile_size=(128, 128) tile_position=(0, 0)  layer=timed_kernel
E   Prior READ AP: PhysicalAccessPattern(ap=[[1024, 128], [1, 3]], offset=512, dtype=dt.float32, dynamic_ap_info=None, memref='pair3', memsetref='pair3_set', shape_register=None, bass_ap=None)
E   Current WRITE AP: PhysicalAccessPattern(ap=[[2048, 128], [1, 128]], offset=1024, dtype=dt.bfloat16, dynamic_ap_info=None, memref='pair3', memsetref='pair3_set', shape_register=None, bass_ap=None)
E   Prior Instruction Traceback:
E     File "test_sim_stack_beit_qwen317_starcoder3.py", line 1161, in test_tile_stack_beit_qwen317_starcoder3
E       _rtest()
E     File "test_sim_stack_beit_qwen317_starcoder3.py", line 867, in test_tile_stack_beit_qwen317_starcoder3
E       _ret = tile_stack_beit_qwen317_starcoder3_kernel(tc, ins, outs)
E     File "src/main.py:12, in tile_stack_beit_qwen317_starcoder3_kernel
E       schedule__run(common_core__Core(tc, ins, outs))
E     File "src/schedule.py:15, in schedule__run
E       schedule__body(k)
E     File "src/schedule.py:36, in schedule__body
E       schedule__beit_qkv(k)
E     File "src/schedule.py:56, in schedule__beit_qkv
E       beit_ln_in__biases(k)
E     File "src/beit/ln_in.py:59, in beit_ln_in__biases
E       k.dve.tensor_copy(out=k["bcol"][:], in_=k.ps[3][:, 512:515]).then_inc(k.s["l.fold"], 1)
E   Current Instruction Traceback:
E     File "test_sim_stack_beit_qwen317_starcoder3.py", line 1161, in test_tile_stack_beit_qwen317_starcoder3
E       _rtest()
E     File "test_sim_stack_beit_qwen317_starcoder3.py", line 867, in test_tile_stack_beit_qwen317_starcoder3
E       _ret = tile_stack_beit_qwen317_starcoder3_kernel(tc, ins, outs)
E     File "src/main.py:12, in tile_stack_beit_qwen317_starcoder3_kernel
E       schedule__run(common_core__Core(tc, ins, outs))
E     File "src/schedule.py:15, in schedule__run
E       schedule__body(k)
E     File "src/schedule.py:36, in schedule__body
E       schedule__beit_qkv(k)
E     File "src/schedule.py:61, in schedule__beit_qkv
E       beit_ln_in__turn(k, 1)
E     File "src/beit/ln_in.py:37, in beit_ln_in__turn
E       t = k.pe.transpose(out[:, kt * 128 : kt * 128 + 128], k["xn"][:, i % 2, kt * 128 : kt * 128 + 128], k["ident"][:])
E   (The other workers' errors are in this exception's `raised`, and on stderr.)
1 failed
~~~

## Why

In src/beit/ln_in.py, biases has the DVE read ps[3] columns 512 to 514, and the PE transposes of turn(1) write the same bank. Before the change, a fold on act waited for l.fold 2 ahead of normalize(1), so l.act 2 came after those reads. The change moves all the folds behind normalize(1) and gives turn(1) a wait for l.fold 2. With that wait the check passed; with only that wait removed, it failed on the bcol copy and a PE transpose. The runs do not isolate the other edits.

The try's forecast named a RaceCondition; worker 1 raised PsumBankConflict.

In these sources, turn(1) followed the DVE bias reads through an earlier act fold or its own l.fold wait, and the version with neither failed.

Read before the verdict: src/beit/ln_in.py:1-70, src/beit/plan.py:1-60, src/qwen317/plan.py:1-60, src/schedule.py:10-89, src/beit/mix.py:1-60, src/common/norms.py:1-80.
